# Will this change to a Trainium2 kernel pass its check?

The kernel runs 3 model parts in a row (falcon3, mt5d, qwen306) on the 8 cores of one Trainium2 chip. It is written with Tile and Bass and kept as a source tree under src/, which a build step joins into one file. The check builds it, runs it in the instruction-level simulator with the race detector on, and compares the outputs with a reference. The source before the change passes.

## The change

~~~diff
--- a/src/common/exchange.py
+++ b/src/common/exchange.py
@@ -1,5 +1,15 @@
+from concourse import mybir
+from concourse.libnrt import ArmIdentity, get_dma_mask_from_physical
+ARMS = 128
+def core_of(arm, rank):
+    first = int(arm) - int(arm) % 8
+    chip = [ArmIdentity(first + q, n=ARMS) for q in range(8)]
+    return next(a.pa for a in chip if a.logical % 8 == rank)
+def route(arm, source, target):
+    return get_dma_mask_from_physical(core_of(arm, source).phys, core_of(arm, target).phys)
 class Exchange:
     def __init__(self, k, sems, shared):
+        self.tc = k.tc
         self.block = k.tc.collective(replica_groups=[list(range(8))], sems=sems, shared_outs=shared)
         self.cc = self.block.__enter__()
         self.free = list(self.cc.sems)
@@ -11,6 +21,14 @@
         self.send(dst, src, block, repeat=pattern)
     def scatter(self, dst, src, pattern, block=False):
         self.send(dst, src, block, rearrange=pattern)
+    def to_first(self, dst, slot, src):
+        sem = self.free.pop(0)
+        for arm in self.tc.SwitchCoreId([mybir.EngineType.Pool], n=ARMS):
+            rank, target = arm.logical % 8, core_of(arm, 0)
+            self.cc.remote_dma(slot(rank), src, remote_sem=sem, pid=target.pnc, routing_id=target.rid,
+                               dma_engine_mask=route(arm, rank, 0))
+            if rank == 0:
+                self.cc.wait_inc(sem, sum(route(arm, r, 0).bit_count() for r in range(8)), acquire=[dst])
     def close(self):
         self.block.__exit__(None, None, None)
 
--- a/src/falcon3/reduce.py
+++ b/src/falcon3/reduce.py
@@ -27,7 +27,7 @@
     k.section.uses("P", p.y0T, c.ident)
     k.section.uses("VA", p.y0r, k.bank[banks[0]], k.bank[banks[1]])
 def send(k):
-    k.x.gather(k.y0_all[:, :], k.f.y0r[:], "R p f -> S (R p) f")
+    k.x.to_first(k.y0_all[:, :], lambda r: k.y0_all[32 * r:32 * r + 32, :], k.f.y0r[:])
 def store(k):
     got = k.y0_all[:, :].rearrange("(r j) d -> r j d", r=8)
     k.sp.dma_start(out=k.outs[0][0:192, :].rearrange("(r j) d -> r j d", r=8), in_=got[:, 0:24, :])
--- a/src/mt5d/reduce.py
+++ b/src/mt5d/reduce.py
@@ -17,7 +17,7 @@
     k.section.uses("V", p.x, k.bank[banks[0]])
     k.section.uses("A", k.bank[banks[1]])
 def send(k):
-    k.x.gather(k.y1_all[:, :], k.m.y1r[:], "R p f -> S (R p) f")
+    k.x.to_first(k.y1_all[:, :], lambda r: k.y1_all[24 * r:24 * r + 24, :], k.m.y1r[:])
 def store(k):
     k.sp.dma_start(out=k.outs[1][:, :], in_=k.y1_all[:, :])
 
~~~

## Review

The diff replaces the gather of y0_all and y1_all with to_first, which reads k.tc and pops a semaphore from the free list. This look follows the names y0_all, y1_all, y0r, y1r, Exchange and the modules' send and store: where are the tiles placed, and who calls these functions in what order?

~~~text
$ grep -rnE 'y0_all|y1_all|y0r|y1r|Exchange|k\.x\b|\.send\b|\.store\b|remote_dma|SwitchCoreId' src
src/schedule.py:2:from src.common.exchange import Exchange
src/schedule.py:33:    attention.send(k, 0)
src/schedule.py:36:    attention.send(k, 1)
src/schedule.py:47:        wo.send(k, t)
src/schedule.py:67:    memory.send(k)
src/schedule.py:68:    down.send(k, 0, 6)
src/schedule.py:84:    qkv.send(k)
src/schedule.py:85:    down.send(k, 6, 16)
src/schedule.py:107:    k.x.gather(p.h_all[:], p.hn[:].rearrange("p i n -> p (i n)"), "R p f -> S p R f")
src/schedule.py:115:    m_ffn.send(k)
src/schedule.py:116:    reduce.send(k)
src/schedule.py:142:    q_ffn.send(k, p.sum1, p.part[0])
src/schedule.py:143:    reduce.store(k)
src/schedule.py:147:    m_reduce.send(k)
src/schedule.py:158:    q_ffn.send(k, p.sum2, p.part[1])
src/schedule.py:162:    m_reduce.store(k)
src/schedule.py:163:    q_ffn.store(k)
src/schedule.py:173:    k.x = Exchange(k, 22, [t[:] for t in into] + [t[:, :] for t in (k.y0_all, k.y1_all, k.tail_all)])
src/schedule.py:178:    k.x.close()
src/qwen306/ffn.py:11:    k.x.gather(dst[:], src[:], "R p f -> S p R f")
src/common/exchange.py:1:class Exchange:
src/common/exchange.py:8:        inc = self.cc.remote_dma_broadcast_einops(dst, src, remote_sem=sem, **pattern)
src/common/exchange.py:11:        self.send(dst, src, block, repeat=pattern)
src/common/exchange.py:13:        self.send(dst, src, block, rearrange=pattern)
src/common/kernel.py:22:        self.y0_all = nc.dram_tensor("y0_all", [256, 2048], BF16)
src/common/kernel.py:23:        self.y1_all = nc.dram_tensor("y1_all", [192, 768], BF16)
src/mt5d/reduce.py:15:    k.section.finish(k.A.up(k.act.copy(p.y1r[:].rearrange("p (c n m) -> p c m n", c=3, m=2), src)), p.y1r)
src/mt5d/reduce.py:20:    k.x.gather(k.y1_all[:, :], k.m.y1r[:], "R p f -> S (R p) f")
src/mt5d/reduce.py:22:    k.sp.dma_start(out=k.outs[1][:, :], in_=k.y1_all[:, :])
src/mt5d/plan.py:59:        self.y1r = E.take("m_y1r", [24, 768], BF16, (M_OUT, Q_ATT))
src/mt5d/memory.py:35:    k.x.gather(p.ck_all[:], p.ck[:].rearrange("p m n -> p (m n)"), "R p f -> S p R f")
src/mt5d/memory.py:36:    k.x.gather(p.cv_all[:], p.cv[:], "R p f -> S p R f")
src/mt5d/memory.py:37:    k.x.gather(k.tail_all[:, :], p.cv2[:], "R p f -> S (R p) f")
src/mt5d/ffn.py:42:    k.x.gather(p.next_in[:], p.next[:].rearrange("p i n -> p (i n)"), "R p f -> S p R f")
src/mt5d/ffn.py:43:    k.x.scatter(p.part_in[:], p.part[:].rearrange("p s i n -> p s (i n)"), "R p S f -> S p R f")
src/mt5d/qkv.py:33:    k.x.gather(p.k_all[:], p.k[:].rearrange("p i n -> p (i n)"), "R p f -> S p R f")
src/mt5d/qkv.py:35:        k.x.gather(p.v_all[u][:], p.v[12 * u:12 * u + 12, :], "R p f -> S (R p) f", block=u == 1)
src/falcon3/down.py:37:    k.x.scatter(p.part_in[:, :, 32 * lo:32 * hi], p.part[:, :, 32 * lo:32 * hi], "R p S f -> S p R f", block)
src/falcon3/reduce.py:23:        dst = p.y0r[:, 1024 * h:1024 * h + 1024].rearrange("p (c n m) -> p c m n", c=4, m=2)
src/falcon3/reduce.py:28:    k.section.uses("VA", p.y0r, k.bank[banks[0]], k.bank[banks[1]])
(47 lines in all)
~~~

The grep shows both tiles as DRAM tensors in src/common/kernel.py lines 22-23, and sends and stores in src/schedule.py from line 33 to 163. From those printed lines this look asks: what stands around each send and store, and what does k.x get at line 173?

~~~text
$ cat -n src/schedule.py | sed -n '100,179p'
100	        q_load.keys(k)
101	        q_load.front(k)
102	        cross.run(k)
103	        out.add_to_x(k, "wco", 1)
104	        p.norm.begin(p.x[:], "mt5d_g_m", p.x_in)
105	        p.norm.end(k.bank[2], p.hn[:], (3, 3))
106	        k.section.uses("V", p.hn)
107	    k.x.gather(p.h_all[:], p.hn[:].rearrange("p i n -> p (i n)"), "R p f -> S p R f")
108	    with Section(k):
109	        tables(k, GELU)
110	        b = reduce.add_up(k, 6, 16, 4, k.A)
111	        reduce.rows(k, (0, 1), (b,))
112	        warm(k, 5, 5)
113	    with Section(k):
114	        m_ffn.run(k)
115	    m_ffn.send(k)
116	    reduce.send(k)
117	def qwen306(k):
118	    p = k.q
119	    with Section(k):
120	        tables(k, LN_EXP)
121	        k.pool.memset(p.qrow[:], 0.0)
122	        p.zeroed = k.G.up(k.pool.memset(p.qpad[:], 0.0))
123	        warm(k, 5, 2)
124	        k.turner.run(k, 16, (0, 1, 2, 3, 7))
125	        k.section.uses("G", p.qpad, p.qrow)
126	    with Section(k):
127	        k.w.hold_sent(k.m.hn)
128	        q_load.values(k)
129	        k.w.hold_sent(k.m.next)
130	        q_load.rest(k)
131	        q_qkv.take_x(k, 4)
132	        h = p.norm.end(k.bank[5], p.h[:], (7, 3))
133	        warm(k, 7, 3)
134	        q_qkv.turn(k, *q_qkv.project(k, h))
135	        warm(k, 7, 5)
136	        k.section.uses("P", p.h)
137	        full, s2 = q_attention.scores(k)
138	        done = q_attention.rows(k, full, s2)
139	        warm(k, 5, 7)
140	        q_attention.mixed(k, done)
141	        q_ffn.parts(k, p.wo, p.mix, 2, 2, p.part[0], p.mix_in, p.w_in["wo"])
142	    q_ffn.send(k, p.sum1, p.part[0])
143	    reduce.store(k)
144	    with Section(k):
145	        m_reduce.run(k, (3, 4))
146	        warm(k, 7, 4)
147	    m_reduce.send(k)
148	    with Section(k):
149	        p.x_in = q_ffn.total(k, p.sum1, 5, p.x)
150	        p.norm.begin(p.x[:], "qwen306_g_m", p.x_in)
151	        h = p.norm.end(k.bank[6], p.h[:], (7, 2))
152	        warm(k, 7, 3)
153	        tables(k, SILU)
154	        hid = q_ffn.hidden(k, h, (0, 1))
155	        q_ffn.parts(k, p.down, p.hid, 3, 2, p.part[1], hid, p.w_in["down"])
156	        k.section.uses("P", p.h)
157	        warm(k, 7, 12)
158	    q_ffn.send(k, p.sum2, p.part[1])
159	    with Section(k):
160	        y2 = q_ffn.total(k, p.sum2, 3, p.y2T)
161	        q_ffn.rows(k, y2, (5, 6))
162	    m_reduce.store(k)
163	    q_ffn.store(k)
164	def run(tc, ins, outs):
165	    k = Kernel(tc, ins, outs)
166	    k.c = Consts(k)
167	    k.f, k.m, k.q = plan.Plan(k.arena), m_plan.Plan(k.arena), q_plan.Plan(k.arena)
168	    f, m, q = k.f, k.m, k.q
169	    m.norm = Columns(k, 6, 32, 768, m.sq, m.hg, m.r)
170	    q.norm = Columns(k, 8, 16, 1024, q.sq, q.hg, q.r)
171	    k.turner = cache.Turner(k)
172	    into = (*f.mix_all, *f.x1_all, f.ssq_all, f.x1_own, f.part_in, m.k_all, *m.v_all, m.ck_all, m.cv_all, m.h_all, m.part_in, m.next_in, q.sum1, q.sum2)
173	    k.x = Exchange(k, 22, [t[:] for t in into] + [t[:, :] for t in (k.y0_all, k.y1_all, k.tail_all)])
174	    with tc.manual_schedule():
175	        falcon3(k)
176	        mt5d(k)
177	        qwen306(k)
178	    k.x.close()
~~~

The lines show reduce.send (116) behind m_ffn.send, reduce.store (143) behind q_ffn.send, m_reduce.store at 162, and 22 semaphores for Exchange at 173. The diff's hunk in src/falcon3/reduce.py is next: how is y0r written, and how does store read y0_all?

~~~text
$ cat -n src/falcon3/reduce.py | sed -n '1,40p'
1	from src.common.arena import BF16
2	def add_up(k, lo, hi, bank, line):
3	    p, c = k.f, k.c
4	    n = 32 * (hi - lo)
5	    b = k.bank[bank]
6	    for s in range(8):
7	        k.pe.matmul(b[:, 0:n], c.ident[:], p.part_in[:, s, 32 * lo:32 * hi], start=s == 0, stop=False)
8	    x1 = p.x1_own[:].rearrange("p r f -> p (r f)")
9	    mm = k.pe.matmul(b[:, 0:n], c.ident[:], x1[:, 32 * lo:32 * hi], start=False, stop=True)
10	    line.wait(k.P.up(mm))
11	    copy = k.act.copy if line is k.A else k.dve.tensor_copy
12	    k.section.uses("P", p.part_in, p.x1_own, c.ident)
13	    k.section.uses("VA", p.y0T, b)
14	    return line.up(copy(p.y0T[:, lo:hi, :], b[:, 0:n].rearrange("p (i n) -> p i n", n=32)))
15	def rows(k, banks, after):
16	    p, c = k.f, k.c
17	    k.P.wait(*after)
18	    for h in range(2):
19	        b = k.bank[banks[h]].bitcast(BF16)
20	        for j in range(8):
21	            full = k.pe.transpose(b[0:32, 128 * j:128 * j + 128], p.y0T[:, 8 * h + j, :], c.ident[:])
22	        src = b[0:32, 0:1024].rearrange("p (c m n) -> p c m n", c=4, m=2)
23	        dst = p.y0r[:, 1024 * h:1024 * h + 1024].rearrange("p (c n m) -> p c m n", c=4, m=2)
24	        line, copy = (k.A, k.act.copy) if h else (k.V, k.dve.tensor_copy)
25	        line.wait(k.P.up(full))
26	        line.up(copy(dst, src))
27	    k.section.uses("P", p.y0T, c.ident)
28	    k.section.uses("VA", p.y0r, k.bank[banks[0]], k.bank[banks[1]])
29	def send(k):
30	    k.x.gather(k.y0_all[:, :], k.f.y0r[:], "R p f -> S (R p) f")
31	def store(k):
32	    got = k.y0_all[:, :].rearrange("(r j) d -> r j d", r=8)
33	    k.sp.dma_start(out=k.outs[0][0:192, :].rearrange("(r j) d -> r j d", r=8), in_=got[:, 0:24, :])
34	    k.sp.dma_start(out=k.outs[0][192:256, :].rearrange("(r j) d -> r j d", r=8), in_=got[:, 24:32, :])
~~~

The schedule lines printed so far do not show what remote_dma does with its slot, semaphore and mask arguments, which the diff sets in to_first. This look asks in lib: where are remote_dma, wait_inc, SwitchCoreId, ArmIdentity and get_dma_mask_from_physical defined?

~~~text
$ grep -rnE 'def (remote_dma|wait_inc|SwitchCoreId|get_dma_mask_from_physical|remote_dma_broadcast|collective|_remote)|class (ArmIdentity|Collective|SwitchCoreId)|dma_engine_mask' lib/concourse
(library or docs, not printed)
~~~

In src/falcon3/reduce.py lines 29-34 both stores read y0_all on k.sp with no rank condition, and y0r is written at line 26 by k.act.copy and k.dve.tensor_copy. The lib list was cut and did not show lib/concourse/tile.py. This look asks: in which Tile lines are wait_inc, remote_dma and SwitchCoreId?

~~~text
$ grep -rnE 'def (remote_dma|wait_inc|SwitchCoreId|remote_dma_broadcast_einops|collective|manual_schedule)\b|class (ArmIdentity|SwitchCoreId|.*Collective.*)\b|def (get_dma_mask_from_physical|_switch_core_id)' lib/concourse
(library or docs, not printed)
~~~

The grep placed the collective context in lib/concourse/tile.py: wait_inc at 727, remote_dma at 1108, SwitchCoreId at 2623. The diff calls wait_inc with acquire in the arms with rank == 0, which are 16 of the 128. This look asks: what does acquire order?

~~~text
$ cat -n lib/concourse/tile.py | sed -n '725,804p'
(library or docs, not printed)
~~~

The last grep named remote_dma at line 1108 of lib/concourse/tile.py, which the diff calls with slot(rank), pid, routing_id and a mask. This look asks: what orders the local source tile?

~~~text
$ cat -n lib/concourse/tile.py | sed -n '1108,1187p'
(library or docs, not printed)
~~~

The lines read so far did not show which cores' outputs are compared. In src/falcon3/reduce.py lines 33-34 the store writes k.outs[0]; following that name and the rank arms of the diff, which src lines define outs, or tell one core from another?

~~~text
$ grep -rnE 'outs\b|arm\b|logical|core[s_ ]|rank|first core|def (finish|uses|hold_sent)|sems|y2_all|y2r|sum2' src
src/main.py:5:def tile_stack_falcon3_mt5d_qwen306_kernel(tc, ins, outs):
src/main.py:6:    schedule.run(tc, ins, outs)
src/schedule.py:6:from src.common.warm import warm
src/schedule.py:17:        k.rank = k.pe.partition_id()
src/schedule.py:30:        warm(k, 7, 2)
src/schedule.py:39:        warm(k, 4, 4)
src/schedule.py:51:        warm(k, 4, 20)
src/schedule.py:89:        warm(k, 7, 16)
src/schedule.py:95:        warm(k, 2, 4)
src/schedule.py:112:        warm(k, 5, 5)
src/schedule.py:123:        warm(k, 5, 2)
src/schedule.py:133:        warm(k, 7, 3)
src/schedule.py:135:        warm(k, 7, 5)
src/schedule.py:137:        full, s2 = q_attention.scores(k)
src/schedule.py:139:        warm(k, 5, 7)
src/schedule.py:146:        warm(k, 7, 4)
src/schedule.py:152:        warm(k, 7, 3)
src/schedule.py:157:        warm(k, 7, 12)
src/schedule.py:158:    q_ffn.send(k, p.sum2, p.part[1])
src/schedule.py:160:        y2 = q_ffn.total(k, p.sum2, 3, p.y2T)
src/schedule.py:164:def run(tc, ins, outs):
src/schedule.py:165:    k = Kernel(tc, ins, outs)
src/schedule.py:172:    into = (*f.mix_all, *f.x1_all, f.ssq_all, f.x1_own, f.part_in, m.k_all, *m.v_all, m.ck_all, m.cv_all, m.h_all, m.part_in, m.next_in, q.sum1, q.sum2)
src/qwen306/plan.py:14:        self.sum2 = C.take("q_sum2", [128, 8, 128], BF16, (M_CO, Q_OUT))
src/qwen306/plan.py:46:        self.y2r = S.take("q_y2r", [16, 1024], BF16, (Q_FFN, Q_OUT))
src/qwen306/attention.py:5:def scores(k):
src/qwen306/ffn.py:39:        line.up(copy(p.y2r[:, 512 * h:512 * h + 512], b[0:16, :]))
src/qwen306/ffn.py:41:    k.section.uses("VA", p.y2r, *(k.bank[i] for i in banks))
src/qwen306/ffn.py:43:    k.sp.dma_start(out=k.outs[2][:, :], in_=k.q.y2r[:])
src/common/warm.py:1:def warm(k, bank, count):
src/common/lines.py:31:    def finish(self, mark, *tensors):
src/common/lines.py:34:    def uses(self, engines, *tensors):
src/common/stream.py:17:    def hold_sent(self, tensor):
src/common/consts.py:10:def per_core_table():
src/common/consts.py:27:        self.core = take("core", [128, 2], F32)
src/common/consts.py:32:        self.table = k.nc.inline_tensor(per_core_table(), "t_core")
src/common/consts.py:57:        self.core_in = b.close()
src/common/exchange.py:2:    def __init__(self, k, sems, shared):
src/common/exchange.py:3:        self.block = k.tc.collective(replica_groups=[list(range(8))], sems=sems, shared_outs=shared)
src/common/exchange.py:5:        self.free = list(self.cc.sems)
(65 lines in all)
~~~

The printed lines define no comparison, and did not show which cores are compared; src/qwen306/ffn.py line 43 stores outs[2] without a rank test. This leaves y0_all and y1_all on ranks other than 0 open. What does the simulator do with DRAM nobody wrote, and which cores count?

~~~text
$ grep -rnE '[Uu]ninit.*(DRAM|HBM|dram)|(DRAM|HBM|dram).*([Uu]ninit|unwritten|never written|poison|NaN)|([Uu]nwritten|poison|NaN).*(DRAM|HBM|dram)|first core|core 0'"'"'?s? output|every core'"'"'?s output|outputs of (every|all|each|the)' docs
(nothing)
~~~

The docs hold no line matching those words, so the question about unwritten DRAM and compared cores stays open. It decides whether ranks 1-7 can store y0_all and y1_all. An earlier grep listed lib/concourse/bass_interp.py: what does that file say of uninitialised or NaN-filled memory?

~~~text
$ grep -rnE '[Uu]ninit|np\.nan|fill_nan|require_finite|[Uu]nwritten|poison|isnan|isfinite' lib/concourse/bass_interp.py
(library or docs, not printed)
~~~

The file points to poison fill: lines 1315-1322 are about filling buffers with 0xFF bytes, which read as NaN in bfloat16, and line 5033 has require_finite on by default. On ranks 1-7 nothing printed writes y0_all after the change. Where is require_finite enforced, and does it cover DMA reads?

~~~text
$ grep -rnE 'require_finite|[Nn]on-?finite|(uninitiali[sz]ed|unwritten) (DRAM|HBM|memory|read)|starts_as_poison' lib/concourse
(library or docs, not printed)
~~~

The list shows NonfiniteError at line 169 of lib/concourse/bass_interp_rust.pyi and require_finite passed on by the test utilities with default True; it does not show whether DMA is covered. The poison of y0_all on ranks 1-7 turns on that: what does the stub say raises the error?

~~~text
$ cat -n lib/concourse/bass_interp_rust.pyi | sed -n '150,215p'
(library or docs, not printed)
~~~

The stub says only that NonfiniteError means a finite check found NaN or non-finite values; it did not show whether DMA is covered, so that stays open. The poison bytes, the stores with no rank test and the target fixed at rank 0 point to NaN on ranks 1-7. What does the check report for the changed kernel?

## Verdict

1. The change replaces the gathers of y0r into y0_all and of y1r into y1_all by remote_dma calls whose target is core_of(arm, 0), with the wait_inc in the rank 0 arms.
2. Before, the gather pattern "R p f -> S (R p) f" gave both DRAM tensors their rows through a broadcast, likely on each core.
3. After it, ranks 1-7 send their rows to rank 0 and receive none. The printed src lines show no other writer of y0_all or y1_all.
4. The readers did not change: src/schedule.py lines 143 and 162 call the stores on each core, and src/falcon3/reduce.py lines 33-34 and src/mt5d/reduce.py line 22 copy the tensors to outs[0] and outs[1] with no rank test.
5. The main risk is therefore a store of unwritten DRAM on ranks 1-7. bass_interp.py around lines 1315-1322 fills with 0xFF the memories it allocates for a core, other than those of kind Pointer; such bytes are NaN in bfloat16; y0_all is likely filled alike. require_finite is True by default at line 5033. That it covers these DMAs, and that outputs of ranks 1-7 are compared, was not shown.
6. Order on rank 0: by the wait_inc text in tile.py a dependent behind the join is held to the highest count among the arms, and acquire names the tensor that the stores read, so the stores there are ordered. Source release is Tile's, by the text of remote_dma, as no local_sem is given.
7. Still open: the mask counts, the 24-row and 32-row transfer shapes, and arms under manual_schedule. They weigh less. Likely result: NaN.

Forecast: NaN or inf.

## The check

~~~text
tile_stack_falcon3_mt5d_qwen306.py: 41 modules, 1682 lines
E   concourse.bass_interp.WorkerFailure: Worker process crashed during simulation: 2 (exit code 1), 3 (exit code 1), 4 (exit code 1), 5 (exit code 1), 6 (exit code 1), 7 (exit code 1), 8 (exit code 1)
E   Worker 2 raised bass_rust.NonfiniteError: y0_all has 393216 nan elements, 100%
E   caused by RuntimeError: in instruction I-3101: OpDebugInfo(OpDebugInfoData { op_name: None, tensorizer_id: None, filename: Some("tile_stack_falcon3_mt5d_qwen306.py"), lineno: Some(756), bass_funcname: Some("falcon3_reduce__store"), kernel_name: Some("test_tile_stack_falcon3_mt5d_qwen306:timed_kernel"), 
E   (The other workers' errors are in this exception's `raised`, and on stderr.)
1 failed
~~~

## Finding the cause

The message names workers 2 to 8, so ranks 1-7, and y0_all fully NaN for 393216 elements, which is 192 rows of 2048, in falcon3_reduce__store; worker 1 is not in that list. A rank 0 arm around the stores can use tc.SwitchCoreId, at tile.py line 2623: which engines and arms does it take?

~~~text
$ cat -n lib/concourse/tile.py | sed -n '2623,2700p'
(library or docs, not printed)
~~~

SwitchCoreId puts the engines it is given into the arms, lets the others bypass them, and its join raises each semaphore lane to the largest value among the arms. If the outputs of ranks 1-7 are compared too, a store on rank 0 alone would not do. How do bass_test_utils.py lines treat outputs per core?

~~~text
$ grep -rnE 'output|expected|assert_close|allclose|per_core|for core|core_id|compare' lib/concourse/bass_test_utils.py
(library or docs, not printed)
~~~

Those lines belong to another entry (kernel_func with output_tensors) and the message names timed_kernel, so they did not show how this check treats outputs per core. The earlier list showed bass2jax.py handing on require_finite too. Does bass2jax.py name timed_kernel, shard outputs, or output checks of ranks?

~~~text
$ grep -rnE 'timed_kernel|out_specs|def assert_(outputs|replicated|close)|replicated|skip_output_check|core_0_only|check_core|require_finite=' lib/concourse/bass2jax.py
(library or docs, not printed)
~~~

The bass2jax.py list holds no comparison of outputs, so compared ranks stay open. The kernel has outs on each core and src/falcon3/reduce.py stores them there. Which lines of docs speak of outputs, the reference, replicas or which core's result is read?

~~~text
$ grep -rnE '[Oo]utputs? |[Rr]eference|replicat|rank 0|core 0|ExternalOutput' docs
(library or docs, not printed)
~~~

The grep pointed to docs/SKILL.md lines 140-143, where a run_kernel test compares outputs with expected values, the text being cut off. Ranks 1-7 can leave outs[0] unwritten if the test reads one core only. What do these lines say about which core or cores are compared?

~~~text
$ cat -n docs/SKILL.md | sed -n '136,150p'
(library or docs, not printed)
~~~

The page says that run_kernel, with check_with_sim at its default, compares with expected_outs and that bytes of an output left unwritten hold 0xFF when no initial_outs is given, but not which cores are compared. If one list serves each core, a rank 0 store leaves NaN in outs. Which lines of test_utils.py handle expected_outs per core and skipping of a core?

~~~text
$ grep -rnE 'expected_outs|num_cores|core_outs|for (core|worker)|\bworker\b.*out|skip_check|initial_outs' lib/concourse/test_utils.py
(nothing)
~~~

A SwitchCoreId around the stores would name the engine behind k.sp, as to_first names mybir.EngineType.Pool. The page read before did not give that name. Which calls of SwitchCoreId or Switch in lib dispatch the SP engine, and with what name?

~~~text
$ grep -rnE 'SwitchCoreId\(|EngineType\.SP\b.*\]' lib/concourse
(library or docs, not printed)
~~~

The pattern matched no line of test_utils.py, and the SwitchCoreId calls shown whole dispatch Pool, so neither question is answered. The file mybir.pyi was named there. How is the SP engine spelled in EngineType, and where does a run_kernel with expected_outs stand?

~~~text
$ grep -rnE '^ +(SP|Pool|DVE|PE)\b.*EngineType|def run_kernel\(|expected_outs\[|expected_outs:|engine=mybir\.EngineType\.SP|EngineType\.SP,' lib/concourse
(library or docs, not printed)
~~~

The name is mybir.EngineType.SP, and run_kernel stands at lib/concourse/bass_test_utils.py line 826 with expected_outs at 828. The compared ranks are still open. What do its parameters and docstring say of outputs on several cores?

~~~text
$ cat -n lib/concourse/bass_test_utils.py | sed -n '826,905p'
(library or docs, not printed)
~~~

The docstring of run_kernel says that in multi-core mode it expects the same output on each core, but the message names timed_kernel, and those lines do not show that this check uses run_kernel. It stays open whether outputs of ranks 1-7 are compared. Does a store on rank 0 alone, where the rows arrive, pass?

NonfiniteError names y0_all in falcon3_reduce__store with 393216 NaN elements: 192 rows of 2048, the whole read of src/falcon3/reduce.py line 33. The workers listed are 2 to 8, ranks 1-7. The change put k.x.to_first in send, and to_first takes its target from core_of(arm, 0), so the rows arrive on rank 0 and y0_all on ranks 1-7 keeps its initial fill, likely the 0xFF poison. The store at src/schedule.py line 143 still runs on each rank, since store has no rank test. The y1_all store in src/mt5d/reduce.py has the same fault at line 22. The patch puts both stores in the rank 0 arms of a switch on SP.

~~~diff
--- a/src/common/exchange.py
+++ b/src/common/exchange.py
@@ -29,6 +29,10 @@
                                dma_engine_mask=route(arm, rank, 0))
             if rank == 0:
                 self.cc.wait_inc(sem, sum(route(arm, r, 0).bit_count() for r in range(8)), acquire=[dst])
+    def on_first(self, engine):
+        for arm in self.tc.SwitchCoreId([engine], n=ARMS):
+            if arm.logical % 8 == 0:
+                yield arm
     def close(self):
         self.block.__exit__(None, None, None)
 
--- a/src/falcon3/reduce.py
+++ b/src/falcon3/reduce.py
@@ -1,3 +1,4 @@
+from concourse import mybir
 from src.common.arena import BF16
 def add_up(k, lo, hi, bank, line):
     p, c = k.f, k.c
@@ -30,6 +31,7 @@
     k.x.to_first(k.y0_all[:, :], lambda r: k.y0_all[32 * r:32 * r + 32, :], k.f.y0r[:])
 def store(k):
     got = k.y0_all[:, :].rearrange("(r j) d -> r j d", r=8)
-    k.sp.dma_start(out=k.outs[0][0:192, :].rearrange("(r j) d -> r j d", r=8), in_=got[:, 0:24, :])
-    k.sp.dma_start(out=k.outs[0][192:256, :].rearrange("(r j) d -> r j d", r=8), in_=got[:, 24:32, :])
+    for _ in k.x.on_first(mybir.EngineType.SP):
+        k.sp.dma_start(out=k.outs[0][0:192, :].rearrange("(r j) d -> r j d", r=8), in_=got[:, 0:24, :])
+        k.sp.dma_start(out=k.outs[0][192:256, :].rearrange("(r j) d -> r j d", r=8), in_=got[:, 24:32, :])
 
--- a/src/mt5d/reduce.py
+++ b/src/mt5d/reduce.py
@@ -18,6 +18,8 @@
     k.section.uses("A", k.bank[banks[1]])
 def send(k):
     k.x.to_first(k.y1_all[:, :], lambda r: k.y1_all[24 * r:24 * r + 24, :], k.m.y1r[:])
+from concourse import mybir
 def store(k):
-    k.sp.dma_start(out=k.outs[1][:, :], in_=k.y1_all[:, :])
+    for _ in k.x.on_first(mybir.EngineType.SP):
+        k.sp.dma_start(out=k.outs[1][:, :], in_=k.y1_all[:, :])
 
~~~

The NaN reads of y0_all on ranks 1-7 should end, since the stores run in rank 0 arms. The kernel likely passes if the check compares the outputs of rank 0; if it compares each rank, outs[0] and outs[1] on ranks 1-7 will likely be reported as NaN or wrong.

~~~text
tile_stack_falcon3_mt5d_qwen306.py: 41 modules, 1690 lines
Relative error of output 0 in the simulator: 4.502e-03
Relative error of output 1 in the simulator: 7.183e-03
Relative error of output 2 in the simulator: 7.098e-03
1 passed
~~~

The fix was run again with one part left out at a time (lines of the changed kernel):
- src/common/exchange.py:32: needed; without it: E   AttributeError: 'common_exchange__Exchange' object has no attribute 'on_first'. Did you mean: 'to_first'?
- src/falcon3/reduce.py:1: needed; without it: E   NameError: name 'mybir' is not defined
- src/falcon3/reduce.py:33: needed; without it: E   concourse.bass_interp.WorkerFailure: Worker process crashed during simulation: 2 (exit code 1), 3 (exit code 1), 4 (exit code 1), 5 (exit code 1), 6 (exit code 1), 7 (exit code 1), 8 (exit code 1)
- src/mt5d/reduce.py:21: needed; without it: E   NameError: name 'mybir' is not defined
- src/mt5d/reduce.py:22: needed; without it: E   concourse.bass_interp.WorkerFailure: Worker process crashed during simulation: 2 (exit code 1), 3 (exit code 1), 4 (exit code 1), 7 (exit code 1), 8 (exit code 1)

## Why

The new to_first in src/common/exchange.py sends the rows of y0r and y1r to core_of(arm, 0), so no send fills y0_all or y1_all on ranks 1-7, while neither store function had a rank test. In falcon3_reduce__store the changed kernel raised NonfiniteError: y0_all held 393216 NaN elements, 100%; workers 2 to 8 were listed. With both stores inside rank 0 arms the kernel passed. With either store's arm left out, workers crashed again, worker 1 not among those listed; these two outputs do not print the error's type. That the NaN came from the 0xFF fill was not isolated.

In these runs, stores of y0_all and y1_all held where they ran on ranks that the sends filled, and failed where they also ran on ranks left out.

Read before the verdict: src/schedule.py:100-179, src/falcon3/reduce.py:1-40, lib/concourse/tile.py:725-804, lib/concourse/tile.py:1108-1187, lib/concourse/bass_interp_rust.pyi:150-215.
